# Will this change to a Trainium2 kernel pass its check?

The kernel runs 3 model parts in a row (swinl, vae, smol135) on the 8 cores of one Trainium2 chip. It is written with Tile and Bass and kept as a source tree under src/, which a build step joins into one file. The check builds it, runs it in the instruction-level simulator with the race detector on, and compares the outputs with a reference. The source before the change passes.

## The change

~~~diff
--- a/src/common/stream.py
+++ b/src/common/stream.py
@@ -1,6 +1,9 @@
-RING = 10
+RING = 4
 def rings(m):
     return [[m.tc.alloc_semaphore(f"stream{r}{k}") for k in range(RING)] for r in "ab"]
+def cut(t, view, src, pieces):
+    n = view.shape[1] // pieces
+    return [(t, view[:, n * k : n * k + n], src[:, n * k : n * k + n]) for k in range(pieces)]
 def send(m, ring, loads, first=0, small=(), sem=None):
     q, each = m.nc.sync, -(-len(small) // max(len(loads), 1))
     for n, (_, out, src) in enumerate(loads):
@@ -10,8 +13,9 @@
         q.dma_start(out=out, in_=src).then_inc(ring[i % RING], 16)
         for _, out, src in small[each * n : each * n + each]:
             q.dma_start(out=out, in_=src).then_inc(sem, 16)
-def landed(engine, ring, i):
-    engine.wait_ge(ring[i % RING], 16 * (i // RING + 1))
+def landed(engine, ring, *loads):
+    for i in loads:
+        engine.wait_ge(ring[i % RING], 16 * (i // RING + 1))
 def finished(ring, loads):
     done = {}
     for i, (t, _, _) in enumerate(loads):
--- a/src/smol135/attn.py
+++ b/src/smol135/attn.py
@@ -1,6 +1,7 @@
 from src.common.api import ALU, COPY, EXP, X, XY, ds
+from src.common import stream
 from src.common.order import whole
-from src.smol135 import rms
+from src.smol135 import plan, rms
 from src.smol135.config import BLOCKS, FEATS, HEADS, PAIRS
 COLS = 6
 QK, V_ = ((1, 0, 384), (2, 384, 768)), (3, 768, 960)
@@ -100,12 +101,15 @@
         if t % 6 == 0:
             P.wait_ge(l.act, act + 1 + t // 6)
         if t == BLOCKS:
-            P.wait_ge(l.dve, dve + 1)
+            P.wait_ge(l.dve, dve + 2)
             P.matmul(m.bank[4][:, 32:50], lhsT=m.c.ones32[:], rhs=d.es[:], start=True, stop=True).then_inc(l.pe, 1)
         for j in range(PAIRS):
             lhs = d.vn[:, j, t, :] if t < BLOCKS else d.vnew[:, j % 3, :, :].rearrange("p c i -> p (c i)")
             i = P.matmul(m.bank[3][:, COLS * j : COLS * j + COLS], lhsT=lhs, rhs=d.e[:, t, COLS * j : COLS * j + COLS], start=t + j == 0, stop=t == BLOCKS, skip_group_check=True)
     i.then_inc(l.pe, 1)
+    stream.landed(V, m.rings[1], *plan.WO)
+    V.tensor_copy(d.wo[64:128, :, :], d.wo[0:64, :, :]).then_inc(l.dve, 1)
+    dve += 1
     V.wait_ge(l.act, act + 2)
     V.tensor_reduce(out=d.es[:], in_=d.e[:].rearrange("p t (j c) -> p j t c", c=2), axis=XY, op=ALU.add).then_inc(l.dve, 1)
     V.wait_ge(l.pe, pe + 1)
@@ -132,6 +136,9 @@
     d, l = m.d, m.lanes[2]
     done = {}
     with m.tc.tile_critical(name="decode_attn", done=done):
+        loads = plan.weights(m, 1)
+        m.nc.sync.wait_ge(l.dve, 1)
+        stream.send(m, m.rings[1], loads)
         tokens(m, l)
         as4 = lambda t: t.rearrange("p (r f b) -> p r f b", r=1, b=2)
         rms.run(m, l, 0, d.x[:].unsqueeze(1), "smol135_g_a", as4(d.h[:, 0:10]), pe=0, act=0, dve=2)
@@ -141,8 +148,9 @@
         scores(m, l, pe=6, dve=17)
         softmax(m, l, pe=8, act=3, dve=21)
         mix(m, l, pe=10, act=3, dve=26)
-        out(m, l, pe=12, dve=31)
+        out(m, l, pe=12, dve=32)
+        done |= stream.finished(m.rings[1], loads)
         done[l.act, 5] = whole([d.r, m.c.eps, m.bank[0], d.raw, d.sc, d.e, m.bank[1], m.bank[2]])
-        done[l.dve, 32] = whole([d.every, d.x, d.sq, d.t, d.r, d.h, m.c.vec[1], d.raw, d.swap, d.vnew, d.qa, d.rt, d.qr, d.kr, d.sc, m.c.newmask, d.nx, d.mx, d.m18, d.dg, d.mb, m.c.tab32, d.e, d.es, d.rec, d.rs2, m.c.sel, d.un, d.mix, d.x1, *m.bank])
+        done[l.dve, 33] = whole([d.wo, d.every, d.x, d.sq, d.t, d.r, d.h, m.c.vec[1], d.raw, d.swap, d.vnew, d.qa, d.rt, d.qr, d.kr, d.sc, m.c.newmask, d.nx, d.mx, d.m18, d.dg, d.mb, m.c.tab32, d.e, d.es, d.rec, d.rs2, m.c.sel, d.un, d.mix, d.x1, *m.bank])
         done[l.pe, 13] = whole([m.c.ones, m.c.ones32, d.sq, d.h, d.w3, d.raw, d.swap, m.c.tab16, d.kr, d.qr, d.kt, d.mx, m.c.tab32, d.dg, d.es, d.vn, d.vnew, d.e, d.wo, d.mix, *m.bank])
 
--- a/src/smol135/plan.py
+++ b/src/smol135/plan.py
@@ -1,6 +1,7 @@
-def cache(m, n):
+def cache(m, n, b):
     t, src = (m.d.kn if n == "k" else m.d.vn), m.ins[f"smol135_{n}_past"]
-    return [(t, t[:, 3 * b : 3 * b + 3].rearrange("p h t d -> p h (t d)"), src[b, :, :, :].rearrange("h (p t) d -> p h (t d)", p=128)) for b in range(2)]
+    return [(t, t[:, 3 * b + h].rearrange("p t d -> p (t d)"), src[b, h, :, :].rearrange("(p t) d -> p (t d)", p=128)) for h in range(3)]
+WO = (4,)
 def weights(m, part):
     d, i, out = m.d, m.ins, []
     first = ((d.w3, d.w3[:, :, 0:576], "w_q"), (d.w3, d.w3[:, :, 576:768], "w_k"), (d.w3, d.w3[:, :, 768:960], "w_v"))
--- a/src/swinl/attn.py
+++ b/src/swinl/attn.py
@@ -11,7 +11,7 @@
         P.wait_ge(l.pool, at.pool + p + 1)
         P.wait_ge(l.act, at.act + ACT[f"k{g}"])
         if p % 2 == 0:
-            landed(P, m.rings[0], plan.BIAS0 if g == 0 else plan.BV + g)
+            landed(P, m.rings[0], *plan.BIAS[g])
     if u >= 4:
         P.wait_ge(l.act, at.act + ACT[f"X{u - 4}"])
     ps = unit(m, u)
--- a/src/swinl/back.py
+++ b/src/swinl/back.py
@@ -1,6 +1,5 @@
 from src.common import consts, stream
 from src.common.order import whole
-from src.smol135 import plan as decode_plan
 from src.swinl import ln2, mlp, oproj, out, plan
 from src.vae import plan as vae_plan
 def run(m):
@@ -13,7 +12,7 @@
         oproj.own_half(m, l)
         oproj.run(m, l, pe=1, dve=2)
         m.nc.sync.wait_ge(l.pe, 5)
-        loads = plan.rest(m) + vae_plan.weights(m) + decode_plan.cache(m, "k") + decode_plan.cache(m, "v")
+        loads = plan.rest(m) + vae_plan.weights(m)
         stream.send(m, m.rings[1], loads)
         ln2.run(m, l, pe=1, act=0, dve=2)
         mlp.run(m, l, pe=7, act=7, dve=15)
--- a/src/swinl/front.py
+++ b/src/swinl/front.py
@@ -32,7 +32,7 @@
         ln1.run(m, l, pe=0, act=0, dve=3)
         nc.scalar.preload_act_table_set("natural_log_exp_and_others")
         at = Lanes(pe=7, act=6, dve=20, pool=2)
-        nc.vector.wait_ge(m.rings[0][plan.TABLES], 16)
+        stream.landed(nc.vector, m.rings[0], plan.TABLES)
         nc.vector.tensor_copy(c.tab16[:, 128:256], c.tab32[:, 128:256]).then_inc(l.dve, 1)
         at = at._replace(dve=at.dve + 1)
         steps(m, l, at)
--- a/src/swinl/ln1.py
+++ b/src/swinl/ln1.py
@@ -8,7 +8,7 @@
 def run(m, l, pe, act, dve):
     s, V, S, P = m.s, m.nc.vector, m.nc.scalar, m.nc.tensor
     def stats(t, p):
-        landed(V, m.rings[0], plan.X0 + t)
+        landed(V, m.rings[0], plan.X[t])
         parts = [s.x[:p, t, 384 * c : 384 * c + 384] for c in range(2)]
         norms.token_stats(V, l, parts, s.st[:p, t, :, :], s.mv[:p, t, :], dve + BN[t] - 1)
         S.wait_ge(l.dve, dve + BN[t] + 1)
--- a/src/swinl/mlp.py
+++ b/src/swinl/mlp.py
@@ -17,7 +17,7 @@
 def down(m, l, u):
     s, P = m.s, m.nc.tensor
     if u in (12, 18):
-        landed(P, m.rings[1], plan.DOWN2 if u == 12 else plan.DOWN3)
+        landed(P, m.rings[1], *plan.DOWN[u // 6])
     for f in range(6):
         out = m.bank[6 + f // 3][:, 160 * (f % 3) : 160 * (f % 3) + 160]
         i = P.matmul(out, lhsT=s.wdn[u // 6][:, u % 6, 128 * f : 128 * f + 128], rhs=s.hid[:, u, :], start=u == 0 and f % 3 == 0, stop=u == HIDDEN - 1, skip_group_check=True)
@@ -40,8 +40,8 @@
             P.wait_ge(l.dve, dve + 2 * u - 2)
         if u >= 4:
             P.wait_ge(l.act, act + u - 3)
-        if u == 18:
-            landed(P, m.rings[1], plan.UP3)
+        if u in (12, 18):
+            landed(P, m.rings[1], *plan.UP[u // 6])
         ps = m.bank[UP[u % 4]][:, 0:160]
         for k in range(6):
             i = P.matmul(ps, lhsT=s.wup[u // 6][:, k, 128 * (u % 6) : 128 * (u % 6) + 128], rhs=s.h2t[:, k, :], start=k == 0, stop=k == 5)
--- a/src/swinl/plan.py
+++ b/src/swinl/plan.py
@@ -1,28 +1,31 @@
-from src.common.api import dram, ds
+from src.common.api import AP, dram, ds
+from src.common.stream import cut
 from src.swinl.config import OWN, TILES
-X0, EYE, WQ, WK, TABLES, BIAS0, WV, BV = 0, 3, 4, 5, 6, 7, 8, 9
+X, EYE, WQ, WK, TABLES, BIAS, WV, BV = (0, 1, 2), 3, (4, 5), (6, 7), 8, ((9, 10), (14, 15), (16, 17)), (11, 12), 13
 def front(m):
     s, c, i = m.s, m.c, m.ins
-    bias = lambda g: (s.bias[g], s.bias[g][:], dram(i["swinl_pos_bias"], 896 + 4 * g * 2559, [[1, 128], [2559, 4], [1, 576]]))
+    weight = lambda t, n: cut(t, t[:], rows(i["swinl_" + n]), 2)
+    bias = lambda g: cut(s.bias[g], s.bias[g][:], dram(i["swinl_pos_bias"], 896 + 4 * g * 2559, [[1, 128], [2559, 4], [1, 576]]), 2)
     out = [(s.x, s.x[:p, t, :], i["swinl_x"][128 * t : 128 * t + p, :]) for t, p in TILES]
-    out += [(c.tab32, c.tab32[:, 0:128], m.tables[:, 0:128]), (s.wq, s.wq[:], rows(i["swinl_w_q"])), (s.wk, s.wk[:], rows(i["swinl_w_k"]))]
-    out += [(c.tab32, c.tab32[:, 128:384], m.tables[:, 128:384]), bias(0), (s.wv, s.wv[:], rows(i["swinl_w_v"]))]
-    return out + [(s.bv, s.bv[:], dram(i["swinl_b_v"], 0, [[0, 128], [1, 384]])), bias(1), bias(2)]
+    out += [(c.tab32, c.tab32[:, 0:128], m.tables[:, 0:128])] + weight(s.wq, "w_q") + weight(s.wk, "w_k")
+    out += [(c.tab32, c.tab32[:, 128:384], m.tables[:, 128:384])] + bias(0) + weight(s.wv, "w_v")
+    return out + [(s.bv, s.bv[:], dram(i["swinl_b_v"], 0, [[0, 128], [1, 384]]))] + bias(1) + bias(2)
 def back(m, pid):
     s, i, half = m.s, m.ins, pid % 2
-    out = [(s.xo, s.xo[:80, :, :], i["swinl_x"][ds(half * OWN, OWN), :].rearrange("(s p) d -> p s d", p=80))]
+    out = [(s.wo, s.wo[:, 3 * k : 3 * k + 3, :], rows(i["swinl_w_o"][ds(at * 384, 384), :])) for k, at in enumerate((half, 1 - half))]
+    out += [(s.xo, s.xo[:80, :, :], i["swinl_x"][ds(half * OWN, OWN), :].rearrange("(s p) d -> p s d", p=80))]
     out += [(s.bo, s.bo[0:1, :], i["swinl_b_o"][:].rearrange("(o f) -> o f", o=1))]
     out += [(m.c.edge, m.c.edge[:], m.edges[ds(pid * 128, 128), :]), (m.c.sel, m.c.sel[:], m.halves[:, :]), (m.c.newmask, m.c.newmask[:2, :], m.newmask[:, :])]
-    out = [(s.wo, s.wo[:, 3 * k : 3 * k + 3, :], rows(i["swinl_w_o"][ds(at * 384, 384), :])) for k, at in enumerate((half, 1 - half))] + out
-    return out + [up(m, 0), down(m, 0), up(m, 1), down(m, 1), up(m, 2)]
-DOWN2, UP3, DOWN3 = 0, 1, 2
+    return out + up(m, 0) + down(m, 0) + up(m, 1) + down(m, 1)
+UP, DOWN = {2: (0, 1, 2), 3: (6, 7, 8)}, {2: (3, 4, 5), 3: (9, 10, 11)}
 def rest(m):
-    return [down(m, 2), up(m, 3), down(m, 3)]
+    return up(m, 2) + down(m, 2) + up(m, 3) + down(m, 3)
 def up(m, c):
-    return m.s.wup[c], m.s.wup[c][:], rows(m.ins["swinl_w_up"][:, 768 * c : 768 * c + 768])
+    return cut(m.s.wup[c], m.s.wup[c][:], rows(m.ins["swinl_w_up"][:, 768 * c : 768 * c + 768]), 3)
 def down(m, c):
-    return m.s.wdn[c], m.s.wdn[c][:], rows(m.ins["swinl_w_down"][768 * c : 768 * c + 768, :])
+    return cut(m.s.wdn[c], m.s.wdn[c][:], rows(m.ins["swinl_w_down"][768 * c : 768 * c + 768, :]), 3)
 def rows(view):
+    view = view if isinstance(view, AP) else view[:, :]
     return view.rearrange("(f p) c -> p f c", p=128)
 def pieces():
     spans = [[(c, max(160 * c, 96 * r - 2), min(160 * c + 160, 96 * r + 98, 768)) for c in range(8)] for r in range(8)]
--- a/src/swinl/qkv.py
+++ b/src/swinl/qkv.py
@@ -10,7 +10,7 @@
         before = BANK_BEFORE[name]
         P.wait_ge(*((l.act, at.act + ACT[before]) if before in ACT else (l.dve, at.dve + DVE[before])))
     if name in ("Q0", "K0", "V1"):
-        landed(P, ring, {"Q": plan.WQ, "K": plan.WK, "V": plan.WV}[name[0]])
+        landed(P, ring, *{"Q": plan.WQ, "K": plan.WK, "V": plan.WV}[name[0]])
     bank = m.bank[PROJECT_BANK[name]]
     for f in range(FEATS):
         if name == "Q0":
--- a/src/vae/attn.py
+++ b/src/vae/attn.py
@@ -1,8 +1,9 @@
-from src.common import norms, pipes
+from src.common import norms, pipes, stream
 from src.common.api import ALU, BF16, COPY, EXP, IDENT, X
 from src.common.consts import column
 from src.common.order import whole
 from src.smol135 import keys
+from src.smol135 import plan as decode_plan
 from src.vae.blocks import aggregate
 from src.vae.config import N, SCALE, TILES
 def normed(m):
@@ -55,13 +56,12 @@
                 V.tensor_scalar(out=v.q2[:, o, :], in0=ps, scalar1=SCALE, scalar2=None, op0=ALU.mult).then_inc(l.dve, 1)
         V.wait_ge(l.pe, 9)
         V.tensor_scalar(out=v.row[0:1, :], in0=m.bank[1][0:1, 0:N], scalar1=SCALE, scalar2=None, op0=ALU.mult).then_inc(l.dve, 1)
-        P.wait_ge(l.act, 3)
-        for j, banks in ((0, (2, 3)), (1, (4, 5))):
-            keys.flip(m, l, 4 + j, banks, pe=9 + 2 * j, act=4 + j, dve=6 + j)
-        V.tensor_copy(m.d.wo[64:128, :, :], m.d.wo[0:64, :, :]).then_inc(l.dve, 1)
-        done[l.act, 6] = whole([v.qt, v.q2, m.d.kt, m.c.vec[1], *m.bank])
-        done[l.dve, 9] = whole([m.d.wo, v.row, v.one, v.bk, v.qt, v.q2, m.d.kt, m.c.vec[1], *m.bank])
-        done[l.pe, 13] = whole([v.wq, v.wkt, v.h, v.qt, v.bk, m.d.kn, m.c.tab16, *m.bank])
+        P.wait_ge(l.act, 4)
+        for j, banks in ((0, (2, 3)), (1, (4, 5)), (2, (7, 0))):
+            keys.flip(m, l, 3 + j, banks, pe=9 + 2 * j, act=4 + j, dve=6 + j)
+        done[l.act, 7] = whole([v.qt, v.q2, m.d.kt, m.c.vec[1], *m.bank])
+        done[l.dve, 9] = whole([v.row, v.one, v.bk, v.qt, v.q2, m.d.kt, m.c.vec[1], *m.bank])
+        done[l.pe, 15] = whole([v.wq, v.wkt, v.h, v.qt, v.bk, m.d.kn, m.c.tab16, *m.bank])
 def scores(m, l):
     v, V, S, P = m.v, m.nc.vector, m.nc.scalar, m.nc.tensor
     for c in range(2):
@@ -93,6 +93,9 @@
     v, l, V, S, P = m.v, m.lanes[0], m.nc.vector, m.nc.scalar, m.nc.tensor
     done = {}
     with m.tc.tile_critical(name="vae_attend", done=done):
+        loads = decode_plan.cache(m, "v", 0) + decode_plan.cache(m, "v", 1) + decode_plan.weights(m, 0)
+        m.nc.sync.wait_ge(l.pe, 2)
+        stream.send(m, m.rings[0], loads)
         scores(m, l)
         rows_of_h(m, l, pe=2, act=2, dve=2)
         V.wait_ge(l.act, 2)
@@ -137,6 +140,7 @@
         V.wait_ge(l.dve, 16)
         V.tensor_copy(v.tail[:].rearrange("p (k t) -> p k t", k=4), v.yt[:, :, 80:96]).then_inc(l.dve, 1)
         S.preload_act_table_set("sqrt_and_others")
+        done |= stream.finished(m.rings[0], loads)
         done[l.act, 7] = whole([v.p, v.sm, v.mx, v.hn, v.ph, v.mix, m.c.vec[1], *m.bank])
         done[l.dve, 17] = whole([v.p, v.sm, v.mx, v.hn, v.pt, v.ph, v.mix, v.yt, v.tail, v.xin, m.c.vec[1], *m.bank])
         done[l.pe, 18] = whole([v.row, v.one, v.q2, v.ht, v.p, v.hn, v.pt, v.ph, v.wv, v.mix, v.wo, m.c.tab16, *m.bank])
--- a/src/vae/blocks.py
+++ b/src/vae/blocks.py
@@ -30,7 +30,7 @@
     v, l, V, S, P = m.v, m.lanes[1], m.nc.vector, m.nc.scalar, m.nc.tensor
     done = {}
     with m.tc.tile_critical(name="vae_first", done=done):
-        loads = decode_plan.weights(m, 0)
+        loads = decode_plan.cache(m, "k", 0)
         m.nc.sync.wait_ge(l.dve, 13)
         stream.send(m, m.rings[0], loads)
         fold_keys(m, l)
@@ -55,18 +55,16 @@
             i = V.bn_stats(out=v.st2l[:, 6 * k : 6 * k + 6], in_=m.bank[FIRST[k]][:, 1 : 1 + N])
         i.then_inc(l.dve, 1)
         S.preload_act_table_set("sqrt_and_others")
-        for j, banks in ((0, (5, 6)), (1, (7, 4))):
-            keys.flip(m, l, j, banks, pe=10 + 2 * j, act=4 + j, dve=14 + j)
         done |= stream.finished(m.rings[0], loads)
-        done[l.act, 6] = whole([v.wkt, v.s1, v.sd, v.sc, v.sh, v.xs, m.c.eps, m.d.kt, *m.bank])
+        done[l.act, 4] = whole([v.wkt, v.s1, v.sd, v.sc, v.sh, v.xs, m.c.eps, *m.bank[:5]])
         done[l.dve, 14] = whole([v.st2l])
-        done[l.dve, 16] = whole([v.wkt, v.ct, v.tmp, v.st1, v.mv, v.d, v.sd, v.sc, v.sh, v.s1, m.d.kt, m.c.vec[1], m.c.edge, *m.bank])
-        done[l.pe, 14] = whole([v.wk, v.wc1, v.mv, v.d, v.s1, m.d.kn, m.c.tab16, m.c.tab32, *m.bank])
+        done[l.dve, 14] = done[l.dve, 14] + whole([v.wkt, v.ct, v.tmp, v.st1, v.mv, v.d, v.sd, v.sc, v.sh, v.s1, m.c.vec[1], m.c.edge, *m.bank[:5]])
+        done[l.pe, 10] = whole([v.wk, v.wc1, v.mv, v.d, v.s1, m.c.tab16, m.c.tab32, *m.bank[:5]])
 def second(m):
     v, l, V, S, P = m.v, m.lanes[0], m.nc.vector, m.nc.scalar, m.nc.tensor
     done = {}
     with m.tc.tile_critical(name="vae_second", done=done):
-        loads = decode_plan.weights(m, 1)
+        loads = decode_plan.cache(m, "k", 1)
         m.nc.sync.wait_ge(l.dve, 11)
         stream.send(m, m.rings[1], loads)
         aggregate(m, l, v.st2)
@@ -91,11 +89,11 @@
             stats(k - 1)
         stats(TILES - 1).then_inc(l.dve, 1)
         S.preload_act_table_set("sqrt_and_others")
-        for j, banks in ((0, (0, 1)), (1, (2, 3))):
-            keys.flip(m, l, 2 + j, banks, pe=6 + 2 * j, act=2 + j, dve=16 + j)
+        for j, banks in ((0, (0, 1)), (1, (2, 3)), (2, (5, 6))):
+            keys.flip(m, l, j, banks, pe=6 + 2 * j, act=2 + j, dve=16 + j)
         done |= stream.finished(m.rings[1], loads)
-        done[l.act, 4] = whole([v.s2, v.sd, v.sc, v.sh, m.c.eps, m.d.kt, *m.bank])
+        done[l.act, 5] = whole([v.s2, v.sd, v.sc, v.sh, m.c.eps, m.d.kt, *m.bank])
         done[l.dve, 16] = whole([v.st3l])
-        done[l.dve, 18] = whole([v.ct, v.st2, v.mv, v.d, v.sd, v.sc, v.sh, v.s2, v.xin, v.xs, m.d.kt, m.c.vec[1], m.c.edge, *m.bank])
-        done[l.pe, 10] = whole([v.wc2, v.mv, v.d, v.s2, m.d.kn, m.c.tab16, m.c.tab32, *m.bank])
+        done[l.dve, 19] = whole([v.ct, v.st2, v.mv, v.d, v.sd, v.sc, v.sh, v.s2, v.xin, v.xs, m.d.kt, m.c.vec[1], m.c.edge, *m.bank])
+        done[l.pe, 12] = whole([v.wc2, v.mv, v.d, v.s2, m.d.kn, m.c.tab16, m.c.tab32, *m.bank])
 
--- a/src/vae/plan.py
+++ b/src/vae/plan.py
@@ -1,7 +1,8 @@
+from src.common.stream import cut
 def weights(m):
     v, i = m.v, m.ins
     rows = lambda n: i["vae_w_" + n][:, :].rearrange("(k p) o -> p k o", p=128)
-    conv = lambda t, n: (t, t[:].rearrange("p j k o -> p (j k) o"), i["vae_w_" + n][:, :, :].rearrange("j (k p) o -> p (j k) o", p=128))
-    out = [conv(v.wc1, "c1"), (v.wk, v.wk[:], rows("k")), conv(v.wc2, "c2")]
+    conv = lambda t, n: cut(t, t[:].rearrange("p j k o -> p (j k) o"), i["vae_w_" + n][:, :, :].rearrange("j (k p) o -> p (j k) o", p=128), 4)
+    out = conv(v.wc1, "c1") + [(v.wk, v.wk[:], rows("k"))] + conv(v.wc2, "c2")
     return out + [(t, t[:], rows(n)) for t, n in ((v.wq, "q"), (v.wv, "v"), (v.wo, "o"))]
 
~~~

## Review

The change cuts the rings from 10 to 4 semaphores and moves the decode cache and weight loads into later criticals. How does send in src/common/stream.py wait before it reuses a ring semaphore, and what does finished return?

~~~text
$ cat -n src/common/stream.py | sed -n '1,40p'
1	RING = 10
2	def rings(m):
3	    return [[m.tc.alloc_semaphore(f"stream{r}{k}") for k in range(RING)] for r in "ab"]
4	def send(m, ring, loads, first=0, small=(), sem=None):
5	    q, each = m.nc.sync, -(-len(small) // max(len(loads), 1))
6	    for n, (_, out, src) in enumerate(loads):
7	        i = first + n
8	        if i >= RING:
9	            q.wait_ge(ring[i % RING], 16 * (i // RING))
10	        q.dma_start(out=out, in_=src).then_inc(ring[i % RING], 16)
11	        for _, out, src in small[each * n : each * n + each]:
12	            q.dma_start(out=out, in_=src).then_inc(sem, 16)
13	def landed(engine, ring, i):
14	    engine.wait_ge(ring[i % RING], 16 * (i // RING + 1))
15	def finished(ring, loads):
16	    done = {}
17	    for i, (t, _, _) in enumerate(loads):
18	        done.setdefault((ring[i % RING], 16 * (i // RING + 1)), []).append(t[:])
19	    return done
~~~

The lines show that send waits for count 16*(i // RING) before reusing a semaphore and finished keys each load by semaphore and count. Which banks and counts does vae_first in src/vae/blocks.py use around keys.flip, and which does vae_second use up to line 80?

~~~text
$ cat -n src/vae/blocks.py | sed -n '1,80p'
1	from src.common import norms, pipes, stream
2	from src.common.api import ALU, COPY, SILU
3	from src.common.consts import column
4	from src.common.order import whole
5	from src.smol135 import keys
6	from src.smol135 import plan as decode_plan
7	from src.vae.config import HALO, N, TILES, WIDE
8	FIRST, SECOND = (0, 1, 2, 3), (5, 6, 7, 4)
9	def aggregate(m, l, every):
10	    for k in range(TILES):
11	        i = m.nc.vector.bn_aggr(out=m.v.mv[:, k, :], in_=every[:, :, 6 * k : 6 * k + 6])
12	    i.then_inc(l.dve, 1)
13	def edges(m, l, t, n, act):
14	    V, w = m.nc.vector, t.shape[2]
15	    V.wait_ge(l.act, act)
16	    for a, side in ((0, 0), (w - n, 1)):
17	        i = V.tensor_scalar(out=t[:, :, a : a + n], in0=t[:, :, a : a + n], scalar1=m.c.edge[:, side : side + 1], scalar2=None, op0=ALU.mult)
18	    i.then_inc(l.dve, 1)
19	def fold_keys(m, l):
20	    v, V, S = m.v, m.nc.vector, m.nc.scalar
21	    for e in range(4):
22	        ps = pipes.flips(m, l, e, [v.wk[:, c, 128 * e : 128 * e + 128] for c in range(4)])
23	        if e % 2 == 0:
24	            V.wait_ge(l.pe, e + 1)
25	            V.tensor_copy(v.wkt[:, e, :], ps).then_inc(l.dve, 1)
26	        else:
27	            S.wait_ge(l.pe, e + 1)
28	            S.activation(out=v.wkt[:, e, :], in_=ps, func=COPY).then_inc(l.act, 1)
29	def first(m):
30	    v, l, V, S, P = m.v, m.lanes[1], m.nc.vector, m.nc.scalar, m.nc.tensor
31	    done = {}
32	    with m.tc.tile_critical(name="vae_first", done=done):
33	        loads = decode_plan.weights(m, 0)
34	        m.nc.sync.wait_ge(l.dve, 13)
35	        stream.send(m, m.rings[0], loads)
36	        fold_keys(m, l)
37	        V.tensor_tensor(out=v.ct[:], in0=column(m, "vae_b_c1c", n=4), in1=column(m, "vae_time", n=4), op=ALU.add)
38	        V.tensor_copy(v.tmp[:, :, 0:48].rearrange("p k (r s) -> p k r s", r=4), v.st1[:, 0:4, :].rearrange("p r (k s) -> p k r s", k=4))
39	        V.tensor_copy(v.tmp[:, :, 48:54], v.st1[:, 4, :].rearrange("p (k s) -> p k s", k=4)[:, :, 0:6]).then_inc(l.dve, 1)
40	        V.wait_ge(l.dve, 3)
41	        for k in range(TILES):
42	            i = V.bn_aggr(out=v.mv[:, k, :], in_=v.tmp[:, k, :])
43	        i.then_inc(l.dve, 1)
44	        norms.group_scale(m, l, 4, v.mv, "vae_g_r1", "vae_b_r1", None, pe=4, act=2, dve=4)
45	        S.preload_act_table_set("silu_and_others")
46	        S.wait_ge(l.dve, 12)
47	        for k in range(TILES):
48	            i = S.activation(out=v.s1[:, k, :], in_=v.xs[:, :, k], func=SILU, scale=v.sc[:, k : k + 1], bias=v.sh[:, k : k + 1])
49	        i.then_inc(l.act, 1)
50	        edges(m, l, v.s1, 2, act=4)
51	        P.wait_ge(l.dve, 13)
52	        pipes.conv(m, l, FIRST, v.wc1, v.s1, WIDE - 2)
53	        for k in range(TILES):
54	            V.wait_ge(l.pe, 7 + k)
55	            i = V.bn_stats(out=v.st2l[:, 6 * k : 6 * k + 6], in_=m.bank[FIRST[k]][:, 1 : 1 + N])
56	        i.then_inc(l.dve, 1)
57	        S.preload_act_table_set("sqrt_and_others")
58	        for j, banks in ((0, (5, 6)), (1, (7, 4))):
59	            keys.flip(m, l, j, banks, pe=10 + 2 * j, act=4 + j, dve=14 + j)
60	        done |= stream.finished(m.rings[0], loads)
61	        done[l.act, 6] = whole([v.wkt, v.s1, v.sd, v.sc, v.sh, v.xs, m.c.eps, m.d.kt, *m.bank])
62	        done[l.dve, 14] = whole([v.st2l])
63	        done[l.dve, 16] = whole([v.wkt, v.ct, v.tmp, v.st1, v.mv, v.d, v.sd, v.sc, v.sh, v.s1, m.d.kt, m.c.vec[1], m.c.edge, *m.bank])
64	        done[l.pe, 14] = whole([v.wk, v.wc1, v.mv, v.d, v.s1, m.d.kn, m.c.tab16, m.c.tab32, *m.bank])
65	def second(m):
66	    v, l, V, S, P = m.v, m.lanes[0], m.nc.vector, m.nc.scalar, m.nc.tensor
67	    done = {}
68	    with m.tc.tile_critical(name="vae_second", done=done):
69	        loads = decode_plan.weights(m, 1)
70	        m.nc.sync.wait_ge(l.dve, 11)
71	        stream.send(m, m.rings[1], loads)
72	        aggregate(m, l, v.st2)
73	        norms.group_scale(m, l, 4, v.mv, "vae_g_r2", "vae_b_r2", v.ct[:], pe=0, act=0, dve=1)
74	        S.preload_act_table_set("silu_and_others")
75	        S.wait_ge(l.dve, 10)
76	        for k in range(TILES):
77	            i = S.activation(out=v.s2[:, k, :], in_=m.bank[FIRST[k]][:, 0 : WIDE - 2], func=SILU, scale=v.sc[:, k : k + 1], bias=v.sh[:, k : k + 1])
78	        i.then_inc(l.act, 1)
79	        edges(m, l, v.s2, 1, act=2)
80	        P.wait_ge(l.dve, 11)
~~~

Which banks, counts and engine orders does vae_queries in src/vae/attn.py have where the change adds a flip?

~~~text
$ cat -n src/vae/attn.py | sed -n '1,80p'
1	from src.common import norms, pipes
2	from src.common.api import ALU, BF16, COPY, EXP, IDENT, X
3	from src.common.consts import column
4	from src.common.order import whole
5	from src.smol135 import keys
6	from src.vae.blocks import aggregate
7	from src.vae.config import N, SCALE, TILES
8	def normed(m):
9	    v, l, V, S = m.v, m.lanes[1], m.nc.vector, m.nc.scalar
10	    done = {}
11	    with m.tc.tile_critical(name="vae_normed", done=done):
12	        aggregate(m, l, v.st3)
13	        norms.group_scale(m, l, 0, v.mv, "vae_g_at", "vae_b_at", None, pe=0, act=0, dve=1)
14	        S.preload_act_table_set("exp_and_others")
15	        V.wait_ge(l.dve, 9)
16	        S.wait_ge(l.dve, 9)
17	        for k in range(TILES):
18	            sc, sh = v.sc[:, k : k + 1], v.sh[:, k : k + 1]
19	            if k < 2:
20	                V.tensor_scalar(out=v.h[:, k, :], in0=v.xin[:, k, :], scalar1=sc, scalar2=sh, op0=ALU.mult, op1=ALU.add).then_inc(l.dve, 1)
21	            else:
22	                S.activation(out=v.h[:, k, :], in_=v.xin[:, k, :], func=IDENT, scale=sc, bias=sh).then_inc(l.act, 1)
23	        done[l.act, 3] = whole([v.h, v.xin, v.sd, v.sc, v.sh, m.c.eps])
24	        done[l.dve, 11] = whole([v.h, v.xin, v.st3, v.mv, v.d, v.sd, v.sc, v.sh, m.c.vec[1], m.bank[0]])
25	        done[l.pe, 2] = whole([v.mv, v.d, m.c.tab32, m.bank[0]])
26	def queries(m):
27	    v, l, V, S, P = m.v, m.lanes[2], m.nc.vector, m.nc.scalar, m.nc.tensor
28	    done = {}
29	    with m.tc.tile_critical(name="vae_queries", done=done):
30	        V.memset(v.row[:], 0.0)
31	        V.memset(v.one[:], 1.0)
32	        V.tensor_copy(v.bk[:], column(m, "vae_b_k", n=4)).then_inc(l.dve, 1)
33	        pipes.dense(m, l, (1, 2, 3, 4), v.wq, v.h, N)
34	        for o in range(TILES):
35	            ps, b = m.bank[1 + o][:, 0:N], column(m, "vae_b_q", o)
36	            if o % 2 == 0:
37	                S.wait_ge(l.pe, o + 1)
38	                S.activation(out=v.qt[:, o, :], in_=ps, func=IDENT, bias=b).then_inc(l.act, 1)
39	            else:
40	                V.wait_ge(l.pe, o + 1)
41	                V.tensor_scalar(out=v.qt[:, o, :], in0=ps, scalar1=b, scalar2=None, op0=ALU.add).then_inc(l.dve, 1)
42	        P.wait_ge(l.act, 2)
43	        P.wait_ge(l.dve, 3)
44	        pipes.dense(m, l, (5, 6, 7, 0), v.wkt, v.qt, N)
45	        for e in range(TILES):
46	            i = P.matmul(m.bank[1][0:1, 0:N], lhsT=v.bk[:, e : e + 1], rhs=v.qt[:, e, :], start=e == 0, stop=e == TILES - 1)
47	        i.then_inc(l.pe, 1)
48	        for o in range(TILES):
49	            ps = m.bank[(5, 6, 7, 0)[o]][:, 0:N]
50	            if o % 2 == 0:
51	                S.wait_ge(l.pe, 5 + o)
52	                S.activation(out=v.q2[:, o, :], in_=ps, func=COPY, scale=SCALE).then_inc(l.act, 1)
53	            else:
54	                V.wait_ge(l.pe, 5 + o)
55	                V.tensor_scalar(out=v.q2[:, o, :], in0=ps, scalar1=SCALE, scalar2=None, op0=ALU.mult).then_inc(l.dve, 1)
56	        V.wait_ge(l.pe, 9)
57	        V.tensor_scalar(out=v.row[0:1, :], in0=m.bank[1][0:1, 0:N], scalar1=SCALE, scalar2=None, op0=ALU.mult).then_inc(l.dve, 1)
58	        P.wait_ge(l.act, 3)
59	        for j, banks in ((0, (2, 3)), (1, (4, 5))):
60	            keys.flip(m, l, 4 + j, banks, pe=9 + 2 * j, act=4 + j, dve=6 + j)
61	        V.tensor_copy(m.d.wo[64:128, :, :], m.d.wo[0:64, :, :]).then_inc(l.dve, 1)
62	        done[l.act, 6] = whole([v.qt, v.q2, m.d.kt, m.c.vec[1], *m.bank])
63	        done[l.dve, 9] = whole([m.d.wo, v.row, v.one, v.bk, v.qt, v.q2, m.d.kt, m.c.vec[1], *m.bank])
64	        done[l.pe, 13] = whole([v.wq, v.wkt, v.h, v.qt, v.bk, m.d.kn, m.c.tab16, *m.bank])
65	def scores(m, l):
66	    v, V, S, P = m.v, m.nc.vector, m.nc.scalar, m.nc.tensor
67	    for c in range(2):
68	        ps = m.bank[1 + c][:N, 0:384]
69	        P.matmul(ps, lhsT=v.row[:], rhs=v.one[:], start=True, stop=False)
70	        for k in range(TILES):
71	            i = P.matmul(ps, lhsT=v.q2[:, k, :], rhs=v.ht[:, k, 384 * c : 384 * c + 384], start=False, stop=k == TILES - 1)
72	        i.then_inc(l.pe, 1)
73	        V.wait_ge(l.pe, c + 1)
74	        i = V.tensor_reduce(out=v.mx[:N, c : c + 1], in_=ps, axis=X, op=ALU.max, negate=True)
75	    i.then_inc(l.dve, 1)
76	    V.wait_ge(l.dve, 1)
77	    V.tensor_tensor(out=v.mx[:N, 2:3], in0=v.mx[:N, 0:1], in1=v.mx[:N, 1:2], op=ALU.min).then_inc(l.dve, 1)
78	    S.wait_ge(l.dve, 2)
79	    for c in range(2):
80	        S.activation(out=v.p[:N, 384 * c : 384 * c + 384], in_=m.bank[1 + c][:N, 0:384], func=EXP, bias=v.mx[:N, 2:3], accum_out=v.sm[:N, c : c + 1]).then_inc(l.act, 1)
~~~

vae_queries fills banks 5, 6, 7 and 0 for q2, and line 55 has the vector engine read bank 0 for o=3, at dve 5. The hazards to check are bank 0 in the third flip (7, 0), the banks in the flip (5, 6), the counts on reused rings and the order of the wo copy. Which lines define keys.flip?

~~~text
$ grep -rnE . src/smol135/keys.py
1:from src.common import pipes
2:from src.common.api import COPY
3:def flip(m, l, j, banks, pe, act, dve):
4:    d, V, S = m.d, m.nc.vector, m.nc.scalar
5:    for a, b, bank in ((0, 8, banks[0]), (8, 11, banks[1])):
6:        ps = pipes.flips(m, l, bank, [d.kn[:, j, t, :] for t in range(a, b)])
7:        out = d.kt[:, j, a:b, :].rearrange("p t k -> p (t k)")
8:        if a == 0:
9:            V.wait_ge(l.pe, pe + 1)
10:            V.tensor_copy(out, ps).then_inc(l.dve, 1)
11:        else:
12:            S.wait_ge(l.pe, pe + 2)
13:            S.activation(out=out, in_=ps, func=COPY).then_inc(l.act, 1)
~~~

In the rest of src/vae/blocks.py, which banks does the second convolution fill and read, and at which pe count is it done?

~~~text
$ cat -n src/vae/blocks.py | sed -n '80,102p'
80	        P.wait_ge(l.dve, 11)
81	        pipes.conv(m, l, SECOND, v.wc2, v.s2, N)
82	        def residual(k):
83	            V.wait_ge(l.pe, 3 + k)
84	            V.scalar_tensor_tensor(out=v.xin[:, k, :], in0=m.bank[SECOND[k]][:, 0:N], scalar=column(m, "vae_b_c2c", k), in1=v.xs[:, HALO : HALO + N, k], op0=ALU.add, op1=ALU.add).then_inc(l.dve, 1)
85	        def stats(k):
86	            V.wait_ge(l.dve, 12 + k)
87	            return V.bn_stats(out=v.st3l[:, 6 * k : 6 * k + 6], in_=v.xin[:, k, :])
88	        residual(0)
89	        for k in range(1, TILES):
90	            residual(k)
91	            stats(k - 1)
92	        stats(TILES - 1).then_inc(l.dve, 1)
93	        S.preload_act_table_set("sqrt_and_others")
94	        for j, banks in ((0, (0, 1)), (1, (2, 3))):
95	            keys.flip(m, l, 2 + j, banks, pe=6 + 2 * j, act=2 + j, dve=16 + j)
96	        done |= stream.finished(m.rings[1], loads)
97	        done[l.act, 4] = whole([v.s2, v.sd, v.sc, v.sh, m.c.eps, m.d.kt, *m.bank])
98	        done[l.dve, 16] = whole([v.st3l])
99	        done[l.dve, 18] = whole([v.ct, v.st2, v.mv, v.d, v.sd, v.sc, v.sh, v.s2, v.xin, v.xs, m.d.kt, m.c.vec[1], m.c.edge, *m.bank])
100	        done[l.pe, 10] = whole([v.wc2, v.mv, v.d, v.s2, m.d.kn, m.c.tab16, m.c.tab32, *m.bank])
~~~

In the second half of src/smol135/attn.py, in what order do the counts of dve, pe and act run through mix and out?

~~~text
$ cat -n src/smol135/attn.py | sed -n '81,150p'
81	    P.wait_ge(l.dve, dve + 2)
82	    P.matmul(m.bank[4][:, 0:18], lhsT=m.c.ones32[:18, :], rhs=d.dg[:18, :], start=True, stop=True).then_inc(l.pe, 1)
83	    V.wait_ge(l.pe, pe + 2)
84	    V.tensor_copy(d.mb[:], m.bank[4][:, 0:18]).then_inc(l.dve, 1)
85	    V.wait_ge(l.dve, dve + 3)
86	    spread = lambda n: d.mb[:].unsqueeze(1).unsqueeze(3).broadcast_to([128, n, 18, 2])
87	    pairs = lambda t, n: t.rearrange("p (t j c) -> p t j c", t=n, c=2)
88	    ps = m.bank[6][:, 0:396]
89	    V.tensor_tensor(out=d.sc[:, 0:6, :].rearrange("p t (j c) -> p t j c", c=2), in0=pairs(ps[:, 0:216], 6), in1=spread(6), op=ALU.subtract).then_inc(l.dve, 1)
90	    V.tensor_tensor(out=d.sc[:, 6:11, :].rearrange("p t (j c) -> p t j c", c=2), in0=pairs(ps[:, 216:396], 5), in1=spread(5), op=ALU.subtract)
91	    new = d.sc[:, 11:12, :].rearrange("p t (j c) -> p t j c", c=2)
92	    V.tensor_tensor(out=new, in0=new, in1=spread(1), op=ALU.subtract).then_inc(l.dve, 1)
93	    for h in range(2):
94	        S.wait_ge(l.dve, dve + 4 + h)
95	        S.activation(out=d.e[:, 6 * h : 6 * h + 6, :], in_=d.sc[:, 6 * h : 6 * h + 6, :], func=EXP).then_inc(l.act, 1)
96	    S.preload_act_table_set("sqrt_and_others")
97	def mix(m, l, pe, act, dve):
98	    d, V, P = m.d, m.nc.vector, m.nc.tensor
99	    for t in range(BLOCKS + 1):
100	        if t % 6 == 0:
101	            P.wait_ge(l.act, act + 1 + t // 6)
102	        if t == BLOCKS:
103	            P.wait_ge(l.dve, dve + 1)
104	            P.matmul(m.bank[4][:, 32:50], lhsT=m.c.ones32[:], rhs=d.es[:], start=True, stop=True).then_inc(l.pe, 1)
105	        for j in range(PAIRS):
106	            lhs = d.vn[:, j, t, :] if t < BLOCKS else d.vnew[:, j % 3, :, :].rearrange("p c i -> p (c i)")
107	            i = P.matmul(m.bank[3][:, COLS * j : COLS * j + COLS], lhsT=lhs, rhs=d.e[:, t, COLS * j : COLS * j + COLS], start=t + j == 0, stop=t == BLOCKS, skip_group_check=True)
108	    i.then_inc(l.pe, 1)
109	    V.wait_ge(l.act, act + 2)
110	    V.tensor_reduce(out=d.es[:], in_=d.e[:].rearrange("p t (j c) -> p j t c", c=2), axis=XY, op=ALU.add).then_inc(l.dve, 1)
111	    V.wait_ge(l.pe, pe + 1)
112	    V.reciprocal(d.rec[:], m.bank[4][:, 32:50]).then_inc(l.dve, 1)
113	    V.wait_ge(l.dve, dve + 2)
114	    V.tensor_tensor(out=d.rs2[:], in0=d.rec[:].unsqueeze(2).broadcast_to([128, 18, 2]), in1=m.c.sel[:, 0:2].unsqueeze(1).broadcast_to([128, 18, 2]), op=ALU.mult).then_inc(l.dve, 1)
115	    V.wait_ge(l.pe, pe + 2)
116	    V.wait_ge(l.dve, dve + 3)
117	    V.tensor_tensor(out=d.un[:], in0=m.bank[3][:, 0:36].rearrange("p (j c) -> p j c", c=2), in1=d.rs2[:], op=ALU.mult).then_inc(l.dve, 1)
118	    V.wait_ge(l.dve, dve + 4)
119	    V.tensor_tensor(out=d.mix[:].rearrange("p b h -> p (b h)"), in0=d.un[:, :, 0], in1=d.un[:, :, 1], op=ALU.add).then_inc(l.dve, 1)
120	def out(m, l, pe, dve):
121	    d, V, P = m.d, m.nc.vector, m.nc.tensor
122	    P.wait_ge(l.dve, dve)
123	    for f in range(FEATS):
124	        n = 128 if f < 4 else 64
125	        for h in range(HEADS):
126	            i = P.matmul(m.bank[5][:n, 2 * f : 2 * f + 2], lhsT=d.wo[:, h, 128 * f : 128 * f + n], rhs=d.mix[:, :, h], start=h == 0, stop=h == HEADS - 1)
127	    i.then_inc(l.pe, 1)
128	    V.wait_ge(l.pe, pe + 1)
129	    V.tensor_tensor(out=d.x1[:, 0:4, :].rearrange("p f b -> p (f b)"), in0=m.bank[5][:, 0:8], in1=d.x[:, 0:4, :].rearrange("p f b -> p (f b)"), op=ALU.add)
130	    V.tensor_tensor(out=d.x1[:64, 4, :], in0=m.bank[5][:64, 8:10], in1=d.x[:64, 4, :], op=ALU.add).then_inc(l.dve, 1)
131	def run(m):
132	    d, l = m.d, m.lanes[2]
133	    done = {}
134	    with m.tc.tile_critical(name="decode_attn", done=done):
135	        tokens(m, l)
136	        as4 = lambda t: t.rearrange("p (r f b) -> p r f b", r=1, b=2)
137	        rms.run(m, l, 0, d.x[:].unsqueeze(1), "smol135_g_a", as4(d.h[:, 0:10]), pe=0, act=0, dve=2)
138	        m.nc.scalar.preload_act_table_set("exp_and_others")
139	        project(m, l, pe=1, act=1, dve=6)
140	        rope(m, l, pe=4, act=3, dve=11)
141	        scores(m, l, pe=6, dve=17)
142	        softmax(m, l, pe=8, act=3, dve=21)
143	        mix(m, l, pe=10, act=3, dve=26)
144	        out(m, l, pe=12, dve=31)
145	        done[l.act, 5] = whole([d.r, m.c.eps, m.bank[0], d.raw, d.sc, d.e, m.bank[1], m.bank[2]])
146	        done[l.dve, 32] = whole([d.every, d.x, d.sq, d.t, d.r, d.h, m.c.vec[1], d.raw, d.swap, d.vnew, d.qa, d.rt, d.qr, d.kr, d.sc, m.c.newmask, d.nx, d.mx, d.m18, d.dg, d.mb, m.c.tab32, d.e, d.es, d.rec, d.rs2, m.c.sel, d.un, d.mix, d.x1, *m.bank])
147	        done[l.pe, 13] = whole([m.c.ones, m.c.ones32, d.sq, d.h, d.w3, d.raw, d.swap, m.c.tab16, d.kr, d.qr, d.kt, d.mx, m.c.tab32, d.dg, d.es, d.vn, d.vnew, d.e, d.wo, d.mix, *m.bank])
~~~

Which loads do weights(m, 0) and weights(m, 1) in src/smol135/plan.py hold, and at which index stands w_o?

~~~text
$ grep -rnE . src/smol135/plan.py
1:def cache(m, n):
2:    t, src = (m.d.kn if n == "k" else m.d.vn), m.ins[f"smol135_{n}_past"]
3:    return [(t, t[:, 3 * b : 3 * b + 3].rearrange("p h t d -> p h (t d)"), src[b, :, :, :].rearrange("h (p t) d -> p h (t d)", p=128)) for b in range(2)]
4:def weights(m, part):
5:    d, i, out = m.d, m.ins, []
6:    first = ((d.w3, d.w3[:, :, 0:576], "w_q"), (d.w3, d.w3[:, :, 576:768], "w_k"), (d.w3, d.w3[:, :, 768:960], "w_v"))
7:    for t, view, n in (first, ((d.wg, d.wg[:], "w_gate"), (d.wu, d.wu[:], "w_up")))[part]:
8:        src = i["smol135_" + n]
9:        out += [(t, view[:, 0:4, :], src[0:512, :].rearrange("(k p) o -> p k o", p=128)), (t, view[0:64, 4, :], src[512:576, :])]
10:    if part:
11:        out += [(d.wo, d.wo[0:64, :, :], i["smol135_w_o"][:, :].rearrange("(h d) o -> d h o", d=64))]
12:        out += [(d.wd, d.wd[:96, :, :], i["smol135_w_down"][:, :].rearrange("(j p) o -> p j o", p=96))]
13:    return out
~~~

keys.flip itself has no wait by the tensor engine; it waits on the vector and scalar side at pe+1 and pe+2. That leaves bank 0 in vae_queries open: the new flip (7, 0) writes it, line 55 of src/vae/attn.py reads it at dve 5. Does pipes.flips hold any wait?

~~~text
$ grep -rnE . src/common/pipes.py
1:from src.common.api import BF16
2:def dense(m, l, banks, w, src, n):
3:    for o in range(4):
4:        for k in range(4):
5:            i = m.nc.tensor.matmul(m.bank[banks[o]][:, 0:n], lhsT=w[:, k, 128 * o : 128 * o + 128], rhs=src[:, k, :], start=k == 0, stop=k == 3)
6:        i.then_inc(l.pe, 1)
7:def conv(m, l, banks, w, src, n):
8:    for o in range(4):
9:        for j in range(3):
10:            for k in range(4):
11:                i = m.nc.tensor.matmul(m.bank[banks[o]][:, 0:n], lhsT=w[:, j, k, 128 * o : 128 * o + 128], rhs=src[:, k, j : j + n], start=j + k == 0, stop=j + k == 5)
12:        i.then_inc(l.pe, 1)
13:def flips(m, l, bank, blocks):
14:    ps = m.bank[bank][:].bitcast(BF16)
15:    for n, block in enumerate(blocks):
16:        i = m.nc.tensor.transpose(out=ps[:, 128 * n : 128 * n + 128], in_=block, identity=m.c.eye)
17:    i.then_inc(l.pe, 1)
18:    return ps[:, 0 : 128 * len(blocks)]
~~~

Where in lib/concourse do tile_critical and the race detector stand?

~~~text
$ grep -rnE 'tile_critical|race_detect|RaceDetect|class .*Race|sem_clear' lib/concourse
(library or docs, not printed)
~~~

pipes.flips holds no wait. So in vae_second the new flip (5, 6) overwrites banks that residual reads at dve 12 and 13, and the last tensor-engine wait printed is dve 11; bank 0 in vae_queries is alike. What does the detector stub, race_detector.pyi, treat as a conflict in lines 1 to 72?

~~~text
$ cat -n lib/concourse/race_detector.pyi | sed -n '1,72p'
(library or docs, not printed)
~~~

In src/swinl/mlp.py, at u of 12 and 18, which engine waits for the parts of up and down that rest(m) lists and swinl_back sends?

~~~text
$ cat -n src/swinl/mlp.py | sed -n '1,65p'
1	from src.common.api import ALU, GELU
2	from src.common.consts import column
3	from src.common.stream import landed
4	from src.swinl import plan
5	from src.swinl.config import HIDDEN
6	UP = (4, 5, 2, 3)
7	RESIDUAL = 10
8	def split_residual(m, l, act, dve):
9	    s, V = m.s, m.nc.vector
10	    for n, (k, c) in enumerate(((1, 0), (1, 1), (0, 0), (0, 1))):
11	        ps, cols = m.bank[2 * k + c][:80, 0:384], slice(384 * c, 384 * c + 384)
12	        if n == 1:
13	            V.wait_ge(l.act, act - 3)
14	        V.tensor_copy(s.x1[:80, 0, k, cols], ps).then_inc(l.dve, 1)
15	        V.wait_ge(l.dve, dve + 2 * n + 1)
16	        V.tensor_tensor(out=s.x1[:80, 1, k, cols], in0=ps, in1=s.x1[:80, 0, k, cols], op=ALU.subtract).then_inc(l.dve, 1)
17	def down(m, l, u):
18	    s, P = m.s, m.nc.tensor
19	    if u in (12, 18):
20	        landed(P, m.rings[1], plan.DOWN2 if u == 12 else plan.DOWN3)
21	    for f in range(6):
22	        out = m.bank[6 + f // 3][:, 160 * (f % 3) : 160 * (f % 3) + 160]
23	        i = P.matmul(out, lhsT=s.wdn[u // 6][:, u % 6, 128 * f : 128 * f + 128], rhs=s.hid[:, u, :], start=u == 0 and f % 3 == 0, stop=u == HIDDEN - 1, skip_group_check=True)
24	        if u == HIDDEN - 1 and f % 3 == 2:
25	            i.then_inc(l.pe, 1)
26	def residual(m):
27	    s, P = m.s, m.nc.tensor
28	    for f in range(6):
29	        for k in range(2):
30	            out = m.bank[6 + f // 3][:, 160 * (f % 3) + 80 * k : 160 * (f % 3) + 80 * k + 80]
31	            for part in range(2):
32	                P.matmul(out, lhsT=s.x1[:80, part, k, 128 * f : 128 * f + 128], rhs=m.c.eye[:80, :80], start=False, stop=False, skip_group_check=True)
33	def run(m, l, pe, act, dve):
34	    s, S, P = m.s, m.nc.scalar, m.nc.tensor
35	    split_residual(m, l, act, dve)
36	    P.wait_ge(l.dve, dve)
37	    P.wait_ge(l.act, act)
38	    for u in range(HIDDEN):
39	        if u in (2, 3):
40	            P.wait_ge(l.dve, dve + 2 * u - 2)
41	        if u >= 4:
42	            P.wait_ge(l.act, act + u - 3)
43	        if u == 18:
44	            landed(P, m.rings[1], plan.UP3)
45	        ps = m.bank[UP[u % 4]][:, 0:160]
46	        for k in range(6):
47	            i = P.matmul(ps, lhsT=s.wup[u // 6][:, k, 128 * (u % 6) : 128 * (u % 6) + 128], rhs=s.h2t[:, k, :], start=k == 0, stop=k == 5)
48	        i.then_inc(l.pe, 1)
49	        S.wait_ge(l.pe, pe + u + 1)
50	        S.activation(out=s.hid[:, u, :], in_=ps, func=GELU, bias=column(m, "swinl_b_up", u)).then_inc(l.act, 1)
51	        if u == RESIDUAL:
52	            P.wait_ge(l.dve, dve + 8)
53	            residual(m)
54	        if u >= 2:
55	            P.wait_ge(l.act, act + u - 1)
56	            down(m, l, u - 2)
57	    for u in (HIDDEN - 2, HIDDEN - 1):
58	        P.wait_ge(l.act, act + u + 1)
59	        down(m, l, u)
~~~

The stub treats two engines in one PSUM bank and quadrant, unordered, as a conflict; the printed mlp.py waits through the tensor engine for down 2, up 3 and down 3, and the diff adds a wait for up 2, the part that moved. Which hazard, if any, does the check report first?

## Verdict

1. The change sets RING to 4, cuts loads into pieces, moves the decode cache and weight loads later, and puts three key flips each in vae_second and vae_queries.
2. Rings: send lines 8-10 wait for the previous 16 before reuse. Rest pieces 0-11 match UP and DOWN; P waits at u = 12 and 18. Front indices match their list. w_o is load 4 of weights(m, 1); V waits for it, and out waits for dve 32.
3. vae_second: the third flip takes banks 5 and 6. residual (blocks.py lines 82-84) reads them on V at dve 12 and 13. P's last wait is dve 11 (line 80); keys.flip and pipes.flips hold no P wait. The old flips took banks 0-3, whose S readers are covered through edges (act 2, dve 11). Nothing orders the new transposes after the reads.
4. vae_queries: the third flip takes 7 and 0. Act 4 covers S's read of bank 7. V reads bank 0 at dve 5 (line 55), yet P last waited for dve 3 (line 43). Old flips took banks 2-5, covered by dve 3 and act 3.
5. Both gaps should fire as unordered PSUM accesses by P and V, even if timing is benign; vae_second should come first.
6. Open: the Tile build's view of done, which weighs less.

Forecast: data race.

## The check

~~~text
tile_stack_swinl_vae_smol135.py: 32 modules, 1408 lines
E   concourse.bass_interp.WorkerRaceCondition: Worker process crashed during simulation: 1 (exit code 1), 2 (exit code 1), 3 (exit code 1), 4 (exit code 1), 5 (exit code 1), 6 (exit code 1), 7 (exit code 1), 8 (exit code 1)
E   Worker 1 raised bass_rust.PsumBankConflict: PSUM bank conflict (core 0): PE WRITE(bank5) and the earlier DVE READ(bank5) both use PSUM bank 5, partitions 0-31, and nothing orders them: the earlier instruction is DVE instruction #159 and engine PE is only synchronized with DVE instructions through #158. Two engines may not access one 2048-byte PSUM bank within the same 32-partition quadrant at the same time, reads included and whether or not their bytes overlap (here partitions 0-127 on DVE and 0-127 on PE): the bank is one single-ported RAM per partition and the hardware does not arbitrate. On trn2 the NEFF runs to completion and NRT reports TRAINIUM_NC_ERROR_TYPE_PSUM_COLLISION (NRT_EXEC_COMPLETED_WITH_ERR, code 1004), a colliding read can return corrupted data and a colliding Activation or DVE write is mostly dropped; measured for every pairing of a PE write, an Activation read or write and a DVE read or write in one block, clean across quadrants and across banks. Order the two with a semaphore wait, or put them on different banks. (neuron-cc's scheduler fences such pairs, in a
E   Prior Instruction I-2697 : DVE TensorScalarPtr wait:S[a_pe]>=66 out=[dt.float32@timed_kernel/v_xin_216_set:[[384, 128], [1, 96]]] in=[dt.float32@bank5_set:[[512, 128], [1, 96]], dt.float32@timed_kernel/c_vec1_102_set+66:[[106, 128], [1, 1]], dt.bfloat16@timed_kernel/v_xs_106_set+8:[[400, 128], [4, 96]]] op0=AluOpType.add reverse0=False op1=AluOpType.add reverse1=False apply_transpose=False is_tensor_scalar_addr=False is_scalar_tensor_tensor=True is_tensor_tensor_scan=False negate_second_output=False  update:S[a_dve]++1 layer=timed_kernel
E   Current Instruction I-2743 :  PE Matmult out=[dt.bfloat16@bank5_set:[[1024, 128], [1, 128]]] in=[dt.bfloat16@timed_kernel/c_tab16_95_set:[[256, 128], [1, 128]], dt.bfloat16@timed_kernel/d_kn_137_set+2816:[[8448, 128], [1, 128]]] start_tensor_calc=True stop_tensor_calc=True is_transpose=True tile_size=(128, 128) tile_position=(0, 0)  layer=timed_kernel
E   Prior READ AP: PhysicalAccessPattern(ap=[[512, 128], [1, 96]], offset=0, dtype=dt.float32, dynamic_ap_info=None, memref='bank5', memsetref='bank5_set', shape_register=None, bass_ap=None)
E   Current WRITE AP: PhysicalAccessPattern(ap=[[1024, 128], [1, 128]], offset=0, dtype=dt.bfloat16, dynamic_ap_info=None, memref='bank5', memsetref='bank5_set', shape_register=None, bass_ap=None)
E   Prior Instruction Traceback:
E     File "test_sim_stack_swinl_vae_smol135.py", line 1161, in test_tile_stack_swinl_vae_smol135
E       _rtest()
E     File "test_sim_stack_swinl_vae_smol135.py", line 867, in test_tile_stack_swinl_vae_smol135
E       _ret = tile_stack_swinl_vae_smol135_kernel(tc, ins, outs)
E     File "src/main.py:22, in tile_stack_swinl_vae_smol135_kernel
E       schedule__run(tc, ins, outs)
E     File "src/schedule.py:34, in schedule__run
E       vae_blocks__second(m)
E     File "src/vae/blocks.py:86, in vae_blocks__second
E       residual(0)
E     File "src/vae/blocks.py:82, in residual
E       V.scalar_tensor_tensor(out=v.xin[:, k, :], in0=m.bank[vae_blocks__SECOND[k]][:, 0:vae_config__N], scalar=common_consts__column(m, "vae_b_c2c", k), in1=v.xs[:, vae_config__HALO : vae_config__HALO + vae_config__N, k], op0=common_api__ALU.add, op1=common_api__ALU.add).then_inc(l.dve, 1)
E   Current Instruction Traceback:
E     File "test_sim_stack_swinl_vae_smol135.py", line 1161, in test_tile_stack_swinl_vae_smol135
E       _rtest()
E     File "test_sim_stack_swinl_vae_smol135.py", line 867, in test_tile_stack_swinl_vae_smol135
E       _ret = tile_stack_swinl_vae_smol135_kernel(tc, ins, outs)
E     File "src/main.py:22, in tile_stack_swinl_vae_smol135_kernel
E       schedule__run(tc, ins, outs)
E     File "src/schedule.py:34, in schedule__run
E       vae_blocks__second(m)
E     File "src/vae/blocks.py:93, in vae_blocks__second
E       smol135_keys__flip(m, l, j, banks, pe=6 + 2 * j, act=2 + j, dve=16 + j)
E     File "src/smol135/keys.py:6, in smol135_keys__flip
E       ps = common_pipes__flips(m, l, bank, [d.kn[:, j, t, :] for t in range(a, b)])
E     File "src/common/pipes.py:16, in common_pipes__flips
E       i = m.nc.tensor.transpose(out=ps[:, 128 * n : 128 * n + 128], in_=block, identity=m.c.eye)
E   (The other workers' errors are in this exception's `raised`, and on stderr.)
1 failed
~~~

## Finding the cause

The check reported a PsumBankConflict on bank 5 in vae_second, between the vector read at blocks.py line 82 and the tensor-engine write from the flip at line 93. Bank 0 in vae_queries has the same gap, though the output does not show it. Do waits for dve 13 and dve 5 before the third flips let the check pass?

The message names a PsumBankConflict on bank 5: the tensor engine writes it through pipes.py line 16 in the flip of blocks.py line 93 of vae_second, while residual(0) (line 82) read it on the vector engine, and nothing orders the two. Residuals 0 and 1 read banks 5 and 6 and raise dve to 12 and 13; the last tensor-engine wait is for dve 11, and keys.flip and pipes.flips add none. The change's third flip, banks (5, 6), set it off. The same gap stands in vae_queries of src/vae/attn.py: the third flip takes banks (7, 0); act 4 covers the scalar read of bank 7, but the vector read of bank 0 raises dve to 5 and the last tensor-engine wait on dve is for dve 3.

~~~diff
--- a/src/vae/attn.py
+++ b/src/vae/attn.py
@@ -58,6 +58,8 @@
         V.tensor_scalar(out=v.row[0:1, :], in0=m.bank[1][0:1, 0:N], scalar1=SCALE, scalar2=None, op0=ALU.mult).then_inc(l.dve, 1)
         P.wait_ge(l.act, 4)
         for j, banks in ((0, (2, 3)), (1, (4, 5)), (2, (7, 0))):
+            if j == 2:
+                P.wait_ge(l.dve, 5)
             keys.flip(m, l, 3 + j, banks, pe=9 + 2 * j, act=4 + j, dve=6 + j)
         done[l.act, 7] = whole([v.qt, v.q2, m.d.kt, m.c.vec[1], *m.bank])
         done[l.dve, 9] = whole([v.row, v.one, v.bk, v.qt, v.q2, m.d.kt, m.c.vec[1], *m.bank])
--- a/src/vae/blocks.py
+++ b/src/vae/blocks.py
@@ -90,6 +90,8 @@
         stats(TILES - 1).then_inc(l.dve, 1)
         S.preload_act_table_set("sqrt_and_others")
         for j, banks in ((0, (0, 1)), (1, (2, 3)), (2, (5, 6))):
+            if j == 2:
+                P.wait_ge(l.dve, 13)
             keys.flip(m, l, j, banks, pe=6 + 2 * j, act=2 + j, dve=16 + j)
         done |= stream.finished(m.rings[1], loads)
         done[l.act, 5] = whole([v.s2, v.sd, v.sc, v.sh, m.c.eps, m.d.kt, *m.bank])
~~~

The conflicts on bank 5, and the likely ones on banks 6 and 0, should be gone, because the tensor engine now waits for the last vector reads of those banks. The waits cannot block, since both vector reads depend on earlier tensor work. The check likely passes.

~~~text
tile_stack_swinl_vae_smol135.py: 32 modules, 1412 lines
Relative error of output 0 in the simulator: 3.998e-03
Relative error of output 1 in the simulator: 4.599e-03
Relative error of output 2 in the simulator: 5.481e-03
1 passed
~~~

The fix was run again with one part left out at a time (lines of the changed kernel):
- src/vae/attn.py:61: needed; without it: E   concourse.bass_interp.WorkerRaceCondition: Worker process crashed during simulation: 1 (exit code 1), 2 (exit code 1), 3 (exit code 1), 4 (exit code 1), 5 (exit code 1), 6 (exit code 1), 7 (exit c
- src/vae/blocks.py:93: needed; without it: E   concourse.bass_interp.WorkerRaceCondition: Worker process crashed during simulation: 1 (exit code 1), 2 (exit code 1), 3 (exit code 1), 4 (exit code 1), 5 (exit code 1), 6 (exit code 1), 7 (exit c

## Why

In vae_second of src/vae/blocks.py the change added a third keys.flip, on banks 5 and 6. residual(0) reads bank 5 on the vector engine and raises dve to 12, but the tensor engine had last waited for dve 11; the run stopped with a PsumBankConflict between that read and the flip's write. In vae_queries of src/vae/attn.py the third flip writes bank 0, whose vector read raises dve to 5, while the tensor engine's last wait on dve was for 3. With waits for dve 13 and dve 5 the check passed; with either left out it ended in a WorkerRaceCondition, whose details are cut off. In these runs, key flips held where waits, direct or through another engine, covered the earlier reads of their banks in the same critical, and failed where a vector read was left uncovered.

Read before the verdict: src/common/stream.py:1-40, src/vae/blocks.py:1-80, src/vae/attn.py:1-80, src/vae/blocks.py:80-102, src/smol135/attn.py:81-150, lib/concourse/race_detector.pyi:1-72, src/swinl/mlp.py:1-65.
